# Will this change to a Trainium2 kernel pass its check?

The kernel runs 3 model parts in a row (nemotron, olmoe, olmo) on the 8 cores of one Trainium2 chip. It is written with Tile and Bass and kept as a source tree under src/, which a build step joins into one file. The check builds it, runs it in the instruction-level simulator with the race detector on, and compares the outputs with a reference. The source before the change passes.

## The change

~~~diff
--- a/src/olmoe/overflow.py
+++ b/src/olmoe/overflow.py
@@ -28,7 +28,7 @@
     in_banks(L, "over", hT[:], 4, columns, F32, times_gain(L, L.gm, 4))
     gate, own = tile([T, XC], F32, "over_gate"), slice(XC * TEAM, None)
     nc.vector.scalar_tensor_tensor(
-        out=gate[:], in0=L.slot[:, own], scalar=float(CAP), in1=L.gates[:, own], op0=ALU.is_ge, op1=ALU.mult
+        out=gate[:], in0=L.slot[:, own], scalar=8.0, in1=L.gates[:, own], op0=ALU.is_ge, op1=ALU.mult
     )
     times(nc, gate[:], gate[:], L.rstd2[:])
     return hT, gate
--- a/src/olmoe/prepare.py
+++ b/src/olmoe/prepare.py
@@ -29,6 +29,7 @@
     nc.gpsimd.iota(
         L.iota[:], pattern=[[1, CAP]], base=0, channel_multiplier=0, allow_small_or_imprecise_dtypes=True
     )
+    nc.gpsimd.memset(L.iota[:, 8:], 1000.0)
     L.causal = const([128, 128], F32, "causal")
     fill_causal(nc, L.causal, [[-1, 128]], NEG)
     L.rowsel = const([128, TR, STEP], BF16, "rowsel")
~~~

## Review

The diff replaces float(CAP) by 8.0 in the overflow gate and sets L.iota columns from 8 on to 1000.0. The open question is what value CAP has and which lines of src/ read or size anything by CAP.

~~~text
$ grep -rnE '\bCAP\b' src
src/olmoe/down.py:3:from src.olmoe.config import CAP, DT, T, TEAM, XC, XT
src/olmoe/down.py:33:    rows, dn = slice(0, CAP * (XC - 1)), dns[r % 2]
src/olmoe/down.py:41:    nc, s, tile = L.nc, slice(CAP * (XC - 1), CAP * XC), L.sb.last.tile
src/olmoe/down.py:56:    s = slice(CAP * x, CAP * (x + 1))
src/olmoe/down.py:58:        ps[s, :], lhsT=L.hid_all[:, r, 128 * i + CAP * x : 128 * i + CAP * (x + 1)],
src/olmoe/experts.py:6:from src.olmoe.config import CAP, D, DT, F, T, TEAM, XC
src/olmoe/experts.py:27:    L.hT = [L.sb.early.tile([128, 4, XC * CAP], BF16, f"hT{n}") for n in range(4)]
src/olmoe/experts.py:51:            s, split = slice(CAP * e, CAP * (e + 1)), n == 1 and e == XC - 1
src/olmoe/experts.py:65:    most, last = slice(0, CAP * (XC - 1)), slice(CAP * (XC - 1), CAP * XC)
src/olmoe/routing.py:4:from src.olmoe.config import CAP, T, TEAM, X, XC, XT
src/olmoe/routing.py:23:    take = L.take_all = work([T, n, CAP], BF16, "take")
src/olmoe/routing.py:25:        out=take[:], in0=bcast_mid(slot[:], CAP), in1=bcast_lead(L.iota[:], n), op=ALU.is_equal
src/olmoe/routing.py:27:    L.take = const([T, XC * CAP], BF16, "take_own")
src/olmoe/routing.py:28:    L.take_f = const([T, XC * CAP], F32, "take_f")
src/olmoe/routing.py:60:        p = slice(e * CAP, (e + 1) * CAP)
src/olmoe/config.py:14:CAP = 32
src/olmoe/overflow.py:5:from src.olmoe.config import CAP, F, KT, T, TEAM, XC
src/olmoe/overflow.py:17:    with L.tc.If(L.counts[XC] > CAP):
src/olmoe/overflow.py:22:            with L.tc.If(L.counts[e] > CAP):
src/olmoe/overflow.py:31:        out=gate[:], in0=L.slot[:, own], scalar=float(CAP), in1=L.gates[:, own], op0=ALU.is_ge, op1=ALU.mult
src/olmoe/overflow.py:50:    with L.tc.If(counts[XC] > CAP) as over:
src/olmoe/overflow.py:52:            with L.tc.If(counts[e] > CAP):
src/olmoe/prepare.py:5:from src.olmoe.config import CAP, DC, EPS, KT, NEG, STEP, TR
src/olmoe/prepare.py:28:    L.iota = const([128, CAP], F32, "iota")
src/olmoe/prepare.py:30:        L.iota[:], pattern=[[1, CAP]], base=0, channel_multiplier=0, allow_small_or_imprecise_dtypes=True
~~~

The grep gives CAP = 32 at config.py line 14 and shows overflow.py lines 17, 22, 50 and 52 comparing counts with CAP, which the diff leaves alone. This look, from those lines, asks what the overflow branch computes and when it runs.

~~~text
$ cat -n src/olmoe/overflow.py | sed -n '1,75p'
1	from src.common.activations import gated, silu
2	from src.common.base import ALU, BF16, ENG, F32
3	from src.common.norms import times
4	from src.common.pe import accumulate, by_dve, in_banks, times_gain, transposed
5	from src.olmoe.config import CAP, F, KT, T, TEAM, XC
6	from src.olmoe.experts import feature_columns
7	ALL = (ENG.Pool, ENG.Activation, ENG.PE, ENG.DVE, ENG.SP)
8	TRANSFERS = XC
9	def make_room(L):
10	    areas = (L.sb.over_team_01, L.sb.over_team_01, L.sb.over_team_2, L.sb.over_team_3)
11	    L.over_team = [area.tile([128, TEAM, 4 * T], BF16, f"over_team{e}") for e, area in enumerate(areas)]
12	    return L.over_team
13	def load_counts(L, engines=ALL):
14	    count = lambda e: L.nc.values_load(L.top_count[0:1, e : e + 1], engines=engines, min_val=0, max_val=T)
15	    return [count(e) for e in range(XC + 1)]
16	def hidden_overflow(L):
17	    with L.tc.If(L.counts[XC] > CAP):
18	        hT, gate = tokens_without_slot(L)
19	        tile = L.sb.over_work.tile
20	        work = tile([T, F], F32, "over_act"), tile([T, F], BF16, "over_hid"), tile([128, 4, T], BF16, "over_hidT")
21	        for e, team in enumerate(L.over_team):
22	            with L.tc.If(L.counts[e] > CAP):
23	                one_expert(L, e, hT, gate[:, e : e + 1], team, work)
24	def tokens_without_slot(L):
25	    nc, tile = L.nc, L.sb.over.tile
26	    hT = tile([128, KT, T], BF16, "over_hT")
27	    columns = lambda ps, k: accumulate(nc, ps, [(feature_columns(L, k), L.c.ident[:])])
28	    in_banks(L, "over", hT[:], 4, columns, F32, times_gain(L, L.gm, 4))
29	    gate, own = tile([T, XC], F32, "over_gate"), slice(XC * TEAM, None)
30	    nc.vector.scalar_tensor_tensor(
31	        out=gate[:], in0=L.slot[:, own], scalar=float(CAP), in1=L.gates[:, own], op0=ALU.is_ge, op1=ALU.mult
32	    )
33	    times(nc, gate[:], gate[:], L.rstd2[:])
34	    return hT, gate
35	def one_expert(L, e, hT, gate, team, work):
36	    nc, (act, hid, hidT) = L.nc, work
37	    names = ("w_gate", "w_up")
38	    ps = {name: L.ps("over", [T, F]) for name in names}
39	    for c in range(2):
40	        for name in names:
41	            pairs = ((hT[:, 8 * c + j], L.w[name, e, c][j]) for j in range(8))
42	            accumulate(nc, ps[name][:], pairs, start=c == 0, stop=c == 1)
43	    silu(nc, act[:], ps["w_gate"][:], scale=L.rstd2[:])
44	    gated(nc, hid[:], ps["w_up"][:], act[:], scale=gate)
45	    in_banks(L, "over", hidT[:], 4, transposed(L, [hid[:, i::4] for i in range(4)]), BF16, by_dve(L))
46	    src = hidT[:].rearrange("p k t -> p (k t)")
47	    nc.scalar.copy(out=L.own.place_in_team(team, 1, TEAM), in_=src.unsqueeze(1))
48	    L.xchg.to_team(team, src, TEAM)
49	def down_overflow(L, counts, add, otherwise):
50	    with L.tc.If(counts[XC] > CAP) as over:
51	        for e, team in enumerate(L.over_team):
52	            with L.tc.If(counts[e] > CAP):
53	                for r in range(TEAM):
54	                    for i, w in enumerate(L.w["w_down"][XC * r + e]):
55	                        add(team[:, r, i * T : (i + 1) * T], w)
56	    with over.Else():
57	        otherwise()
~~~

The grep also shows routing.py line 25 comparing slot with L.iota to make take. This look, from that line, asks how slot is numbered, how take, gates and counts follow from it, and which engine reads L.iota.

~~~text
$ cat -n src/olmoe/routing.py | sed -n '1,80p'
1	from concourse import mybir
2	from src.common.base import ALU, AXIS, BF16, F32, bcast_lead, bcast_mid
3	from src.common.pe import by_dve, in_banks, spread_rows, transposed
4	from src.olmoe.config import CAP, T, TEAM, X, XC, XT
5	def spread_gates(L):
6	    nc = L.nc
7	    ps = L.ps("gates", [T, X])
8	    spread_rows(nc, ps[:], L.rows["gates"][:].rearrange("a (j x) -> a j x", j=8), L.spread)
9	    every = L.sb.work.tile([T, X], F32, "gates_all")
10	    nc.vector.tensor_copy(out=every[:], in_=ps[:])
11	    L.gates = L.sb.const.tile([T, XT + XC], F32, "gates")
12	    nc.scalar.copy(out=L.gates[:, 0:XT], in_=L.own.part_of_team(every, XT, TEAM))
13	    nc.scalar.copy(out=L.gates[:, XT:], in_=L.own.part(every, XC))
14	def assign_slots(L):
15	    nc, n, work, const = L.nc, XT + XC, L.sb.work.tile, L.sb.const.tile
16	    mask = work([T, n], BF16, "mask")
17	    nc.vector.tensor_scalar(out=mask[:], in0=L.gates[:], scalar1=0.0, scalar2=None, op0=ALU.not_equal)
18	    ps = L.ps("slot", [T, n])
19	    nc.tensor.matmul(ps[:], lhsT=L.before[:], rhs=mask[:], start=True, stop=True)
20	    slot = L.slot = const([T, n], F32, "slot")
21	    nc.vector.scalar_tensor_tensor(out=slot[:], in0=ps[:], scalar=1.0, in1=mask[:], op0=ALU.add, op1=ALU.mult)
22	    nc.vector.tensor_scalar(out=slot[:], in0=slot[:], scalar1=-1.0, scalar2=None, op0=ALU.add)
23	    take = L.take_all = work([T, n, CAP], BF16, "take")
24	    nc.vector.tensor_tensor(
25	        out=take[:], in0=bcast_mid(slot[:], CAP), in1=bcast_lead(L.iota[:], n), op=ALU.is_equal
26	    )
27	    L.take = const([T, XC * CAP], BF16, "take_own")
28	    L.take_f = const([T, XC * CAP], F32, "take_f")
29	    for out in (L.take, L.take_f):
30	        nc.vector.tensor_copy(out=out[:], in_=take[:, XT:].rearrange("p x s -> p (x s)"))
31	def slots_on_partitions(L):
32	    L.put = L.sb.const.tile([128, TEAM, T], BF16, "put")
33	    flat = L.take_all[:].rearrange("p x s -> p (x s)")
34	    blocks = [flat[:, r * 128 : (r + 1) * 128] for r in range(TEAM)]
35	    in_banks(L, "put", L.put[:], TEAM, transposed(L, blocks), BF16, by_dve(L))
36	def count_tokens(L):
37	    nc, gates, work = L.nc, L.rows["gates"], L.sb.work.tile
38	    mask = work([16, 8 * X], BF16, "count_mask")
39	    nc.vector.tensor_scalar(out=mask[:], in0=gates[:], scalar1=0.0, scalar2=None, op0=ALU.not_equal)
40	    ps = L.ps("count", [1, 8 * X])
41	    nc.tensor.matmul(ps[:], lhsT=L.c.ones[0:16, 0:1], rhs=mask[:], start=True, stop=True)
42	    count = work([1, X], F32, "count")
43	    nc.vector.tensor_reduce(
44	        out=count[:], in_=ps[:].rearrange("o (j x) -> o x j", j=8), axis=AXIS.X, op=ALU.add
45	    )
46	    L.top_count = L.sb.const.tile([1, XC + 1], mybir.dt.int32, "top_count")
47	    by_place = count[:].rearrange("o (r e) -> o e r", e=XC)
48	    nc.vector.tensor_reduce(out=L.top_count[:, 0:XC], in_=by_place, axis=AXIS.X, op=ALU.max)
49	    nc.vector.tensor_reduce(out=L.top_count[:, XC:], in_=count[:], axis=AXIS.X, op=ALU.max)
50	def slot_scales(L):
51	    nc, const = L.nc, L.sb.const.tile
52	    cols = const([T, XC + 1], F32, "slot_cols")
53	    nc.vector.tensor_copy(out=cols[:, 0:XC], in_=L.gates[:, XT:])
54	    nc.vector.tensor_copy(out=cols[:, XC : XC + 1], in_=L.rstd2[:])
55	    ps = L.ps("scales", [128, XC + 1])
56	    nc.tensor.matmul(ps[:], lhsT=L.take_f[:], rhs=cols[:], start=True, stop=True)
57	    L.r_slot, L.gr_slot = (const([128, 1], F32, name) for name in ("r_slot", "gr_slot"))
58	    nc.vector.tensor_copy(out=L.r_slot[:], in_=ps[:, XC : XC + 1])
59	    for e in range(XC):
60	        p = slice(e * CAP, (e + 1) * CAP)
61	        nc.vector.tensor_tensor(out=L.gr_slot[p], in0=ps[p, e : e + 1], in1=L.r_slot[p], op=ALU.mult)
~~~

The diff adds a second write to L.iota, and routing.py line 25 is one reader. This look, from the hunk in prepare.py, asks which lines of src/ name iota at all.

~~~text
$ grep -rnE iota src
src/olmoe/routing.py:25:        out=take[:], in0=bcast_mid(slot[:], CAP), in1=bcast_lead(L.iota[:], n), op=ALU.is_equal
src/olmoe/prepare.py:28:    L.iota = const([128, CAP], F32, "iota")
src/olmoe/prepare.py:29:    nc.gpsimd.iota(
src/olmoe/prepare.py:30:        L.iota[:], pattern=[[1, CAP]], base=0, channel_multiplier=0, allow_small_or_imprecise_dtypes=True
~~~

The overflow branch and its add run behind counts above CAP, slot is a rank starting likely at 0, and routing.py line 25 is the reader of L.iota. The hazards are tokens of rank 8 to 31 lost, the memset unordered against that read, and the gpsimd slice write. This look, from the CAP import, asks for T, X, XC and TEAM.

~~~text
$ cat -n src/olmoe/config.py | sed -n '1,50p'
1	from src.common.base import EVERY, N_CORES
2	T = 128
3	D = 2048
4	DC = D // N_CORES
5	TR = T // N_CORES
6	HL = 2
7	HD = 128
8	X = 32
9	XC = X // N_CORES
10	TEAM = 4
11	XT = XC * TEAM
12	DT = D // TEAM
13	F = 512
14	CAP = 32
15	KT = D // 128
16	EPS = 1e-05
17	SCORE_SCALE = 0.088388348
18	NEG = -1.0e30
19	STEP = 7
20	NEXT_T = 48
21	def input_shard_spec():
22	    return {
23	        "w_q": (None, EVERY),
24	        "w_k": (None, EVERY),
25	        "w_v": (None, EVERY),
26	        "w_o": (EVERY, None),
27	        "g_qn": (EVERY,),
28	        "g_kn": (EVERY,),
29	        "w_gate": (EVERY, None, None),
30	        "w_up": (EVERY, None, None),
31	        "w_down": ("core_a", None, ("core_b", "hbm")),
32	    }
~~~

The iota grep shows the table written in prepare.py lines 28 to 30. This look, from that hunk, asks on which engine and under which tile pool these writes run and how L.before is filled.

~~~text
$ cat -n src/olmoe/prepare.py | sed -n '1,60p'
1	from src.common.base import ALU, BF16, F32, bcast_lead
2	from src.common.constants import clear, fill_causal, fill_residues, match, select
3	from src.common.pe import spread_rows
4	from src.common.stream import Load
5	from src.olmoe.config import CAP, DC, EPS, KT, NEG, STEP, TR
6	def load_small_inputs(L):
7	    ins, tile, loads, L.rows = L.ins, L.sb.rows.tile, [], {}
8	    def rows16(name, shape, src):
9	        L.rows[name] = tile([16, *shape], BF16, f"rows_{name}")
10	        loads.append(Load(L.rows[name], src))
11	    rows16("g_a", [128], ins["g_a"].rearrange("(a f) -> a f", a=16))
12	    for name in ("cos", "sin", "gates"):
13	        rows16(name, [8 * ins[name].shape[1]], ins[name].rearrange("(a j) f -> a (j f)", a=16))
14	    rows16("g_m", [2, 64], ins["g_m"].rearrange("(c a f) -> a c f", c=2, a=16))
15	    L.gqk_row = tile([1, 2, DC], BF16, "gqk_row")
16	    loads += [Load(L.gqk_row, ins[g][:].unsqueeze(0), L.gqk_row[:, i]) for i, g in enumerate(("g_qn", "g_kn"))]
17	    L.stream.small("e", loads)
18	def make_constants(L):
19	    nc, const, ones = L.nc, L.sb.const.tile, L.c.ones_f
20	    L.spread = L.sb.make.tile([16, 8, 128], BF16, "spread")
21	    match(nc, L.spread[:], bcast_lead(ones[0:16], 8), [[-1, 8], [1, 128]], -8)
22	    L.eps = const([128, 1], F32, "e_eps")
23	    nc.gpsimd.memset(L.eps[:], EPS)
24	    L.half_ident = const([128, 128], BF16, "half_ident")
25	    nc.gpsimd.tensor_scalar(out=L.half_ident[:], in0=L.c.ident[:], scalar1=0.5, scalar2=None, op0=ALU.mult)
26	    L.before = const([128, 128], BF16, "before")
27	    select(nc, L.before[:], ones[:], [[1, 128]], ALU.is_gt, -1)
28	    L.iota = const([128, CAP], F32, "iota")
29	    nc.gpsimd.iota(
30	        L.iota[:], pattern=[[1, CAP]], base=0, channel_multiplier=0, allow_small_or_imprecise_dtypes=True
31	    )
32	    L.causal = const([128, 128], F32, "causal")
33	    fill_causal(nc, L.causal, [[-1, 128]], NEG)
34	    L.rowsel = const([128, TR, STEP], BF16, "rowsel")
35	    L.ownsel = const([128, TR, STEP], BF16, "ownsel")
36	    clear(nc, L.rowsel, L.ownsel)
37	def finish_constants(L):
38	    nc = L.nc
39	    nc.scalar.copy(out=L.ownsel[:, :, 0:1], in_=L.own.part(L.c.ident, TR).unsqueeze(2))
40	    fill_residues(nc, L.rowsel[:, :, 0], L.c.ident)
41	def spread_input_gain(L):
42	    ps = L.ps("ga", [128, KT])
43	    spread_rows(L.nc, ps[:], L.rows["g_a"][:].rearrange("a (j f) -> a j f", j=8), L.spread)
44	    L.ga = L.sb.const.tile([128, KT], F32, "ga")
45	    L.nc.vector.tensor_copy(out=L.ga[:], in_=ps[:])
46	def spread_expert_gain(L):
47	    ps = L.ps("gm", [128, 2, 8])
48	    for c in range(2):
49	        spread_rows(L.nc, ps[:, c], L.rows["g_m"][:, c].rearrange("a (j f) -> a j f", j=8), L.spread)
50	    L.gm = L.sb.const.tile([128, KT], F32, "gm")
51	    L.nc.vector.tensor_copy(out=L.gm[:], in_=ps[:].rearrange("p c j -> p (c j)"))
~~~

config.py gives T = 128, X = 32, XC = 4 by N_CORES = 8 (likely), TEAM = 4; prepare.py lines 23 to 29 write on gpsimd. This look, from gates in load_small_inputs, asks how reference.py makes gates.

~~~text
$ grep -rnE 'gate|top|router|random|seed|expert|tol|def |where|mask' reference.py
1:"""3 layers in a row; each one after the first takes the top-left block of the output before it, and every output is returned.
3:2. One OLMoE-style layer on a 128-token prompt: 32 small experts, 4 chosen for each token; the gate weights are an input.
10:def _draw(key, shape, scale, shift):
11:    return (shift + scale * jax.random.normal(key, shape, jnp.float32)).astype(jnp.bfloat16)
13:def _angles(first, count, width, base):
17:def _gates(key, tokens, experts, picks):
18:    logits = jax.random.normal(key, (tokens, experts), jnp.float32)
19:    cut = jnp.sort(logits, axis=-1)[:, experts - picks][:, None]
20:    return jax.nn.softmax(jnp.where(logits >= cut, logits, -jnp.inf), axis=-1)
22:def setup_inputs():
23:    ks = jax.random.split(jax.random.key(0), 40)
24:    return {'nemotron_x': _draw(ks[0], (192, 3072), 1.0, 0.0), 'nemotron_g_a': _draw(ks[1], (3072,), 0.1, 1.0), 'nemotron_b_a': _draw(ks[2], (3072,), 0.1, 0.0), 'nemotron_w_q': _draw(ks[3], (3072, 3072), 0.023455, 0.0), 'nemotron_w_k': _draw(ks[4], (3072, 1024), 0.023455, 0.0), 'nemotron_w_v': _draw(ks[5], (3072, 10
26:def _ln(v, gain, bias, eps):
30:def _turn_nemotron(v, cos, sin):
35:def _rms(v, gain, eps):
38:def _turn_olmoe(v, cos, sin):
43:def _turn_olmo(v, cos, sin):
48:def _nemotron(x, g_a, b_a, w_q, w_k, w_v, w_o, g_m, b_m, w_up, w_down, cos, sin):
58:    s = jnp.where(gap >= 0, s, -jnp.inf)
69:def _olmoe(x, g_a, w_q, w_k, w_v, g_qn, g_kn, w_o, g_m, w_gate, w_up, w_down, cos, sin, gates):
70:    x, g_a, w_q, w_k, w_v, g_qn, g_kn, w_o, g_m, w_gate, w_up, w_down, cos, sin, gates = (a.astype(jnp.float32) for a in (x, g_a, w_q, w_k, w_v, g_qn, g_kn, w_o, g_m, w_gate, w_up, w_down, cos, sin, gates))
81:    s = jnp.where(gap >= 0, s, -jnp.inf)
86:    hid = jax.nn.silu(jnp.einsum('td,xdf->xtf', h, w_gate)) * jnp.einsum('td,xdf->xtf', h, w_up)
87:    y = jnp.einsum('tx,xtd->td', gates, jnp.einsum('xtf,xfd->xtd', hid, w_down))
91:def _olmo(x, w_q, w_k, w_v, g_qn, g_kn, k_past, v_past, w_o, g_a2, w_gate, w_up, w_down, g_m2, cos, sin):
92:    x, w_q, w_k, w_v, g_qn, g_kn, k_past, v_past, w_o, g_a2, w_gate, w_up, w_down, g_m2, cos, sin = (a.astype(jnp.float32) for a in (x, w_q, w_k, w_v, g_qn, g_kn, k_past, v_past, w_o, g_a2, w_gate, w_up, w_down, g_m2, cos, sin))
107:    hid = jax.nn.silu(x @ w_gate) * (x @ w_up)
113:def reference(nemotron_x, nemotron_g_a, nemotron_b_a, nemotron_w_q, nemotron_w_k, nemotron_w_v, nemotron_w_o, nemotron_g_m, nemotron_b_m, nemotron_w_up, nemotron_w_down, nemotron_cos, nemotron_sin, olmoe_g_a, olmoe_w_q, olmoe_w_k, olmoe_w_v, olmoe_g_qn, olmoe_g_kn, olmoe_w_o, olmoe_g_m, olmoe_w_gate, olmoe_w_up, ol
115:    y1 = _olmoe(y0[:128, :2048], olmoe_g_a, olmoe_w_q, olmoe_w_k, olmoe_w_v, olmoe_g_qn, olmoe_g_kn, olmoe_w_o, olmoe_g_m, olmoe_w_gate, olmoe_w_up, olmoe_w_down, olmoe_cos, olmoe_sin, olmoe_gates)
116:    y2 = _olmo(y1[:48, :2048], olmo_w_q, olmo_w_k, olmo_w_v, olmo_g_qn, olmo_g_kn, olmo_k_past, olmo_v_past, olmo_w_o, olmo_g_a2, olmo_w_gate, olmo_w_up, olmo_w_down, olmo_g_m2, olmo_cos, olmo_sin)
~~~

routing.py lines 23 to 35 and overflow.py lines 49 to 57 leave open what rows of hT and down get from take. This look, from the CAP lines 33, 41 and 56 that the grep printed in down.py, asks how the down result is put back to tokens and what otherwise does.

~~~text
$ cat -n src/olmoe/down.py | sed -n '1,75p'
1	from src.common.base import BF16, ENG
2	from src.common.pe import accumulate, copy_by, keep_warm, transposed
3	from src.olmoe.config import CAP, DT, T, TEAM, XC, XT
4	from src.olmoe.overflow import down_overflow, load_counts
5	HALF = DT // 2
6	WARM_SENT, WARM_ON = 22, 16
7	def down(L):
8	    nc, late = L.nc, L.sb.late.tile
9	    ps_y = [L.ps("y", [T, HALF]) for _ in range(2)]
10	    add_to(L, ps_y, L.half_ident[:], L.x2_cols, start=True)
11	    counts = load_counts(L, (ENG.PE,))
12	    keep_warm(L, WARM_SENT)
13	    down_overflow(L, counts, lambda lhsT, rhs: add_to(L, ps_y, lhsT, rhs), lambda: keep_warm(L, WARM_ON))
14	    dns = [late([128, DT], BF16, f"dn{n}") for n in range(2)]
15	    steps = last_expert_by_token(L)
16	    next(steps)
17	    for r in range(TEAM - 1):
18	        ps = L.ps("dn", [128, DT])
19	        for i in range(4):
20	            for x in range(XC):
21	                expert_rows(L, ps[:], r, x, i)
22	        if r == 0:
23	            by_token = next(steps)
24	        copy_by(nc, r)(out=dns[r % 2][:], in_=ps[:])
25	        if r:
26	            add_to(L, ps_y, L.put[:, r - 1], dns[(r - 1) % 2])
27	    r = TEAM - 1
28	    ps = L.ps("dn", [128, DT])
29	    for i in range(4):
30	        for x in range(XC - 1):
31	            expert_rows(L, ps[:], r, x, i)
32	    add_to(L, ps_y, L.put[:, r - 1], dns[(r - 1) % 2])
33	    rows, dn = slice(0, CAP * (XC - 1)), dns[r % 2]
34	    nc.vector.tensor_copy(out=dn[rows], in_=ps[rows])
35	    for i in range(4):
36	        add_to(L, ps_y, by_token[:, i], L.w["w_down"][XT - 1][i])
37	    add_to(L, ps_y, L.put[rows, r], dn[rows], stop=True)
38	    L.y = L.sb.y.tile([T, DT], BF16, "y")
39	    L.y_moves = [copy_by(nc, n)(out=L.y[:, HALF * n : HALF * (n + 1)], in_=ps_y[n][:]) for n in range(2)]
40	def last_expert_by_token(L):
41	    nc, s, tile = L.nc, slice(CAP * (XC - 1), CAP * XC), L.sb.last.tile
42	    ps = L.ps("last_rows", [128, 4, 128], BF16)
43	    transpose = transposed(L, [L.hid_all[:, TEAM - 1, 128 * i + s.start : 128 * (i + 1)] for i in range(4)])
44	    for i in range(4):
45	        transpose(ps[s, i], i)
46	    rows = tile([128, 4, 128], BF16, "last_rows")
47	    nc.vector.tensor_copy(out=rows[s], in_=ps[s])
48	    yield
49	    ps = L.ps("by_token", [128, 4, T])
50	    for i in range(4):
51	        nc.tensor.matmul(ps[:, i], lhsT=rows[s, i], rhs=L.put[s, TEAM - 1], start=True, stop=True)
52	    out = tile([128, 4, T], BF16, "last_by_token")
53	    nc.scalar.copy(out=out[:], in_=ps[:])
54	    yield out
55	def expert_rows(L, ps, r, x, i):
56	    s = slice(CAP * x, CAP * (x + 1))
57	    L.nc.tensor.matmul(
58	        ps[s, :], lhsT=L.hid_all[:, r, 128 * i + CAP * x : 128 * i + CAP * (x + 1)],
59	        rhs=L.w["w_down"][XC * r + x][i], start=(i == 0), stop=(i == 3),
60	    )
61	def add_to(L, ps_y, lhsT, rhs, start=False, stop=False):
62	    for n in range(2):
63	        accumulate(L.nc, ps_y[n][:], [(lhsT, rhs[:, HALF * n : HALF * (n + 1)])], start=start, stop=stop)
~~~

L.take of routing.py line 27 must feed the slotted tokens, and the CAP grep named experts.py lines 27, 51 and 65. This look, from those lines, asks whether the expert path reads tokens by take alone.

~~~text
$ cat -n src/olmoe/experts.py | sed -n '1,80p'
1	from src.common.activations import gated, norm_table, silu, silu_table
2	from src.common.base import BF16, F32
3	from src.common.norms import inverse_rms
4	from src.common.order import relay
5	from src.common.pe import in_banks, keep_warm, times_gain, transposed
6	from src.olmoe.config import CAP, D, DT, F, T, TEAM, XC
7	from src.olmoe.loads import down_loads
8	from src.olmoe.routing import slot_scales
9	WAIT_UP = 8
10	def gather(L):
11	    gather_tokens(L)
12	    token_rms(L)
13	    L.ps_g, L.ps_u = (L.ps(name, [128, F]) for name in ("gate", "up"))
14	    L.ps_last = [L.ps("last", [128, F // 2]) for _ in range(2)]
15	    gate_up_half(L, 0)
16	def expand(L):
17	    L.stream.load("e_down", down_loads(L))
18	    slot_scales(L)
19	    gate_up_half(L, 1, wait=WAIT_UP)
20	    hidden(L)
21	    exchange_hidden(L)
22	def feature_columns(L, k):
23	    c, j = divmod(k, 8)
24	    return L.x2[:, 1024 * c + j : 1024 * (c + 1) : 8]
25	def gather_tokens(L):
26	    nc = L.nc
27	    L.hT = [L.sb.early.tile([128, 4, XC * CAP], BF16, f"hT{n}") for n in range(4)]
28	    banks, move = [L.ps("gather", [128, 4, 128]) for _ in range(4)], times_gain(L, L.gm, 4)
29	    with relay(L, "e_gather", moved=(L.x2, L.take, L.gm)) as by_hand:
30	        for n, (ps, hT) in enumerate(zip(banks, L.hT)):
31	            for i in range(4):
32	                mm = nc.tensor.matmul(
33	                    ps[:, i], lhsT=feature_columns(L, 4 * n + i), rhs=L.take[:], start=True, stop=True
34	                )
35	            by_hand.made(mm)
36	            by_hand.move(0, n + 1, lambda: move(n, hT[:], ps[:]), tiles=(hT, ps))
37	def token_rms(L):
38	    nc = L.nc
39	    L.rstd2 = L.sb.const.tile([T, 1], F32, "rstd2")
40	    inverse_rms(nc, L.rstd2[:], L.x2[:], L.sb.junk.tile([T, D], BF16, "sq_junk2")[:], L.eps)
41	    silu_table(nc)
42	    L.x2_cols = L.sb.late.tile([T, DT], BF16, "x2_cols")
43	    nc.scalar.copy(out=L.x2_cols[:], in_=L.own.place_in_team(L.x2, DT, TEAM))
44	def gate_up_half(L, c, wait=0):
45	    for n, (ps, name) in enumerate(((L.ps_g, "w_gate"), (L.ps_u, "w_up"))):
46	        if n:
47	            keep_warm(L, wait)
48	        alone = [(j, XC - 1, h) for h in range(2) for j in range(8)] if n and c else []
49	        order = [(j, e, h) for j in range(8) for e in range(XC) for h in range(2)]
50	        for j, e, h in [x for x in order if x not in alone] + alone:
51	            s, split = slice(CAP * e, CAP * (e + 1)), n == 1 and e == XC - 1
52	            if h and not split:
53	                continue
54	            cols = slice(F // 2 * h, F // 2 * (h + 1)) if split else slice(0, F)
55	            L.nc.tensor.matmul(
56	                (L.ps_last[h] if split else ps)[s, :],
57	                lhsT=L.hT[2 * c + j // 4][:, j % 4, s], rhs=L.w[name, e, c][j][:, cols],
58	                start=(c == 0 and j == 0), stop=(c == 1 and j == 7),
59	            )
60	def hidden(L):
61	    nc, tile = L.nc, L.sb.late.tile
62	    act = L.sb.early.tile([128, F], F32, "act")
63	    silu(nc, act[:], L.ps_g[:], scale=L.r_slot[:])
64	    hid = L.sb.early.tile([128, F], BF16, "e_hid", at=0)
65	    most, last = slice(0, CAP * (XC - 1)), slice(CAP * (XC - 1), CAP * XC)
66	    for rows, cols, ps in (
67	        (most, slice(0, F), L.ps_u),
68	        (last, slice(0, F // 2), L.ps_last[0]),
69	        (last, slice(F // 2, F), L.ps_last[1]),
70	    ):
71	        gated(nc, hid[rows, cols], ps[rows], act[rows, cols], scale=L.gr_slot[rows])
72	    L.hidT = tile([128, 4, 128], BF16, "hidT")
73	    in_banks(L, "hidT", L.hidT[:], 2, transposed(L, [hid[:, k::4] for k in range(4)]), BF16)
74	def exchange_hidden(L):
75	    src = L.hidT[:].rearrange("p k c -> p (k c)")
76	    L.nc.scalar.copy(out=L.own.place_in_team(L.hid_all, 1, TEAM), in_=src.unsqueeze(1))
77	    L.xchg.to_team(L.hid_all, src, TEAM)
78	    norm_table(L.nc)
~~~

reference.py line 3 gives 128 tokens, 32 experts and 4 picks per token; down.py and experts.py serve the slotted path through take and put. This look, from setup_inputs at line 22, asks what scale the OLMoE weights have.

~~~text
$ cat -n reference.py | sed -n '1,25p'
1	"""3 layers in a row; each one after the first takes the top-left block of the output before it, and every output is returned.
2	1. One Nemotron-Mini-4B layer on a 192-token prompt: squared ReLU, rotary on half of each head.
3	2. One OLMoE-style layer on a 128-token prompt: 32 small experts, 4 chosen for each token; the gate weights are an input.
4	3. One OLMo-2-1B layer, one new token for each of 48 sequences with a cache.
5	"""
6	import jax
7	import jax.numpy as jnp
8	kernel_name = 'stack_nemotron_olmoe_olmo'
9	
10	def _draw(key, shape, scale, shift):
11	    return (shift + scale * jax.random.normal(key, shape, jnp.float32)).astype(jnp.bfloat16)
12	
13	def _angles(first, count, width, base):
14	    steps = base ** (-jnp.arange(0, width, 2, dtype=jnp.float32) / width)
15	    return jnp.arange(first, first + count, dtype=jnp.float32)[:, None] * steps[None, :]
16	
17	def _gates(key, tokens, experts, picks):
18	    logits = jax.random.normal(key, (tokens, experts), jnp.float32)
19	    cut = jnp.sort(logits, axis=-1)[:, experts - picks][:, None]
20	    return jax.nn.softmax(jnp.where(logits >= cut, logits, -jnp.inf), axis=-1)
21	
22	def setup_inputs():
23	    ks = jax.random.split(jax.random.key(0), 40)
24	    return {'nemotron_x': _draw(ks[0], (192, 3072), 1.0, 0.0), 'nemotron_g_a': _draw(ks[1], (3072,), 0.1, 1.0), 'nemotron_b_a': _draw(ks[2], (3072,), 0.1, 0.0), 'nemotron_w_q': _draw(ks[3], (3072, 3072), 0.023455, 0.0), 'nemotron_w_k': _draw(ks[4], (3072, 1024), 0.023455, 0.0), 'nemotron_w_v': _draw(ks[5], (3072, 1024), 0.018042, 0.0), 'nemotron_w_o': _draw(ks[6], (3072, 3072), 0.036084, 0.0), 'nemotron_g_m': _draw(ks[7], (3072,), 0.1, 1.0), 'nemotron_b_m': _draw(ks[8], (3072,), 0.1, 0.0), 'nemotron_w_up': _draw(ks[9], (3072, 9216), 0.018042, 0.0), 'nemotron_w_down': _draw(ks[10], (9216, 3072), 0.010417, 0.0), 'nemotron_cos': jnp.cos(_angles(0, 192, 64, 10000.0)).astype(jnp.bfloat16), 'nemotron_sin': jnp.sin(_angles(0, 192, 64, 10000.0)).astype(jnp.bfloat16), 'olmoe_g_a': _draw(ks[13], (2048,), 0.1, 1.0), 'olmoe_w_q': _draw(ks[14], (2048, 2048), 0.028726, 0.0), 'olmoe_w_k': _draw(ks[1
25
~~~

prepare.py lines 28 to 31 write L.iota inside make_constants, and overflow.py line 17 sits in hidden_overflow. This look, from those two names and assign_slots, asks where they are called, where L.counts is set, and where hand-ordered sections are opened.

~~~text
$ grep -rnE 'make_constants|hidden_overflow|assign_slots|count_tokens|slots_on_partitions|L\.counts|tile_critical|no_sync|unordered' src
src/nemotron/start.py:15:    make_constants(L)
src/nemotron/start.py:30:def make_constants(L):
src/schedule.py:30:from src.olmoe.overflow import hidden_overflow
src/schedule.py:54:    e_prepare.make_constants(e)
src/schedule.py:78:        hidden_overflow(e)
src/schedule.py:82:        o_prepare.make_constants(o)
src/common/stream.py:31:        with self.tc.tile_critical(name=f"load_{name}", done=done) as section:
src/common/stream.py:46:        with self.tc.tile_critical(name=f"small_{name}", done={(sem, 16 * len(loads)): tiles}):
src/common/order.py:15:        return self.tc.tile_critical(name=name, done=done)
src/olmoe/routing.py:14:def assign_slots(L):
src/olmoe/routing.py:31:def slots_on_partitions(L):
src/olmoe/routing.py:36:def count_tokens(L):
src/olmoe/overflow.py:16:def hidden_overflow(L):
src/olmoe/overflow.py:17:    with L.tc.If(L.counts[XC] > CAP):
src/olmoe/overflow.py:22:            with L.tc.If(L.counts[e] > CAP):
src/olmoe/rows.py:8:from src.olmoe.routing import assign_slots, count_tokens, slots_on_partitions, spread_gates
src/olmoe/rows.py:16:    assign_slots(L)
src/olmoe/rows.py:17:    slots_on_partitions(L)
src/olmoe/rows.py:18:    count_tokens(L)
src/olmoe/rows.py:23:    L.counts = load_counts(L)
src/olmoe/prepare.py:18:def make_constants(L):
src/olmo/prepare.py:19:def make_constants(L):
~~~

The grep puts make_constants at schedule.py line 54 and hidden_overflow at line 78; the scale of the OLMoE expert weights was cut off and not shown. This look, from those lines, asks whether make_constants precedes the routing read of L.iota and stands outside any hand-ordered section.

~~~text
$ cat -n src/schedule.py | sed -n '38,90p'
38	    o = Layer(p, "olmo", p.outs[2], O_BANKS)
39	    nemotron(p.arena.enter, n, e)
40	    olmoe(p.arena.enter, n, e, o)
41	    olmo(p.arena.enter, e, o, p)
42	def nemotron(enter, n, e):
43	    enter("n.start")
44	    n_start(n)
45	    enter("n.attend")
46	    n_attend(n)
47	    enter("n.project")
48	    sent = n_project(n)
49	    enter("n.up")
50	    n.own.fetch()
51	    n_loads.load_third(n, [sent])
52	    n.c.fill_rest()
53	    e_prepare.load_small_inputs(e)
54	    e_prepare.make_constants(e)
55	    n_expand(n)
56	    enter("n.down")
57	    e_loads.load_ahead(e)
58	    n_loads.load_fourth(n)
59	    e_prepare.finish_constants(e)
60	    e.x = e.sb.x.tile([NEXT_T, NEXT_D], BF16, "e_x")
61	    with n.xchg.block("sum", (*n_down.make_room(n), e.x), n_down.TRANSFERS + n_finish.TRANSFERS):
62	        n_down.contract(n)
63	        enter("n.finish")
64	        n_finish.finish(n, e.x, lambda: (e_loads.load_behind(e, n.xchg.sent(e.x)), e_prepare.spread_input_gain(e)))
65	def olmoe(enter, n, e, o):
66	    enter("e.attend")
67	    with e.xchg.block("rows", e_attend.make_room(e), e_attend.TRANSFERS):
68	        e_attend.attend(e)
69	        n_finish.store(n, e.x)
70	        enter("e.rows")
71	        rows(e)
72	        enter("e.share")
73	        share(e)
74	    enter("e.gather")
75	    room = (*make_overflow_room(e), *e_finish.make_room(e), *o_qkv.make_early_room(o))
76	    with e.xchg.block("hidden", room, OVERFLOW_TRANSFERS + e_finish.TRANSFERS + 1):
77	        e_gather(e)
78	        hidden_overflow(e)
79	        enter("e.expand")
80	        e_expand(e)
81	        o_prepare.load_small_inputs(o)
82	        o_prepare.make_constants(o)
83	        enter("e.down")
84	        o_loads.load_first(o)
85	        e_down(e)
86	        enter("e.finish")
87	        o_loads.load_cache(o, e.y_moves)
88	        e_finish.finish(e, o.x_halves)
89	        enter("o.start")
90	        o_prepare.build_rotation(o)
~~~

schedule.py shows make_constants at line 54 in nemotron and rows(e) at line 71 in olmoe, so the writes of L.iota precede its read in program order, and lines 53 to 55 show no block around the call. Expert weight scale, exact counts and tolerance were not read. Does the loss of ranks 8 to 31 show in the outputs?

## Verdict

1. The change sets columns 8 to 31 of L.iota to 1000.0 and lowers the gate threshold from CAP = 32 (config.py 14) to 8.0.
2. Before: routing.py 24-26 matches slot with 0 to 31, so ranks below 32 get a column of take; overflow.py 30-32 gates ranks of 32 and above. The two sets covered each token once.
3. Now take serves ranks 0 to 7; the gate keeps ranks from 8 on. The Ifs at overflow.py 17, 22, 50 and 52 still ask for counts above 32. An expert place with 9 to 32 tokens runs neither path for ranks 8 and above. Each place's count is the maximum over the experts at that place, and the last count is the maximum over all experts (routing.py 47-49), so another expert at the same place can open the branch.
4. Size: reference.py 3 gives 128 x 4 = 512 picks over 32 experts, mean 16. Slots serve at most 32 x 8 = 256, so at least 256 picks need the overflow path; counts above 32 are likely rare or absent.
5. Order: the iota and memset are both issued on gpsimd, before rows(e) (schedule.py 54, 71); the vector read is likely ordered by Tile, whose code was not read, so that hazard is weighed as open but small.
6. Memory and NaN: no tile is added or resized. Empty take columns give zero sums, hence zero r_slot and gr_slot (routing.py 56-61): likely finite zeros.
7. Weighing most: the lost expert contributions, likely beyond the unread tolerance, in the OLMoE output and the layer after it.

Forecast: wrong values.

## The check

~~~text
tile_stack_nemotron_olmoe_olmo.py: 49 modules, 2629 lines
Relative error of output 0 in the simulator: 6.282e-03
Relative error of output 1 in the simulator: 1.186e-01
Relative error of output 2 in the simulator: 4.852e-02
E   AssertionError: relative error 1.185722e-01 > 2e-2 in output 1
E   assert 0.11857219632435584 < 0.02
1 failed
~~~

## Finding the cause

The check failed in output 1 with 1.186e-01 against 2e-2, while output 0 stands at 6.282e-03, which fits lost expert terms. This look, from that message, asks whether check.log names any other fault, such as a race or an uninitialized read.

~~~text
$ grep -rnE 'Error|error|Race|uninit|conflict|nan|crash|warn|E  ' check.log
28:E   AssertionError: relative error 1.185722e-01 > 2e-2 in output 1
29:E   assert 0.11857219632435584 < 0.02
~~~

The failure names values of output 1 and the four Ifs of overflow.py still ask for more than CAP. A cure that opens the branch from 8 on would run it in the check. This look, from overflow.py lines 10 to 26, asks where the over areas are placed.

~~~text
$ grep -rnE 'over_team|over_work|"over"|\bover\b|\.over\b' src
src/olmoe/overflow.py:10:    areas = (L.sb.over_team_01, L.sb.over_team_01, L.sb.over_team_2, L.sb.over_team_3)
src/olmoe/overflow.py:11:    L.over_team = [area.tile([128, TEAM, 4 * T], BF16, f"over_team{e}") for e, area in enumerate(areas)]
src/olmoe/overflow.py:12:    return L.over_team
src/olmoe/overflow.py:19:        tile = L.sb.over_work.tile
src/olmoe/overflow.py:21:        for e, team in enumerate(L.over_team):
src/olmoe/overflow.py:25:    nc, tile = L.nc, L.sb.over.tile
src/olmoe/overflow.py:28:    in_banks(L, "over", hT[:], 4, columns, F32, times_gain(L, L.gm, 4))
src/olmoe/overflow.py:38:    ps = {name: L.ps("over", [T, F]) for name in names}
src/olmoe/overflow.py:45:    in_banks(L, "over", hidT[:], 4, transposed(L, [hid[:, i::4] for i in range(4)]), BF16, by_dve(L))
src/olmoe/overflow.py:50:    with L.tc.If(counts[XC] > CAP) as over:
src/olmoe/overflow.py:51:        for e, team in enumerate(L.over_team):
src/olmoe/overflow.py:56:    with over.Else():
src/olmoe/plan.py:27:    "over": Span(R4 + 4096, 5120, "e.gather", "e.gather"),
src/olmoe/plan.py:28:    "over_work": Span(R6, 5984, "e.gather", "e.gather"),
src/olmoe/plan.py:29:    "over_team_01": Span(SIDE, 8 * KIB, "e.gather", "e.down"),
src/olmoe/plan.py:30:    "over_team_2": Span(SIDE + 20 * KIB, 4 * KIB, "e.gather", "e.down"),
src/olmoe/plan.py:31:    "over_team_3": Span(R3 + 1024, 4096, "e.gather", "e.down"),
src/olmoe/plan.py:42:    "over": (2, 3, 4),
~~~

hidden_overflow sends through L.xchg.to_team at overflow.py line 48, inside the block of schedule.py line 76 that counts OVERFLOW_TRANSFERS. This look, from those lines, asks where to_team and block are defined, so that the receipt of team can be followed when branches run or are skipped.

~~~text
$ grep -rnE 'def to_team|def block|TRANSFERS|wait_inc' src
src/nemotron/down.py:6:TRANSFERS = 3
src/nemotron/finish.py:5:TRANSFERS = 4
src/schedule.py:29:from src.olmoe.overflow import TRANSFERS as OVERFLOW_TRANSFERS
src/schedule.py:61:    with n.xchg.block("sum", (*n_down.make_room(n), e.x), n_down.TRANSFERS + n_finish.TRANSFERS):
src/schedule.py:67:    with e.xchg.block("rows", e_attend.make_room(e), e_attend.TRANSFERS):
src/schedule.py:76:    with e.xchg.block("hidden", room, OVERFLOW_TRANSFERS + e_finish.TRANSFERS + 1):
src/schedule.py:97:    with o.xchg.block("olmo", o_qkv.make_room(o), o_project.TRANSFERS):
src/schedule.py:108:    with o.xchg.block("last", room, o_finish.TRANSFERS + e_finish.COLLECTIONS):
src/common/collect.py:29:                self.cc.wait_inc(sem, len(pieces) * sum(m.bit_count() for m in masks), acquire=[whole])
src/common/collect.py:31:                self.cc.wait_inc(
src/common/collect.py:43:                    self.cc.wait_inc(sem, total, acquire=[place(r)[:] for r in ranks])
src/common/collect.py:50:    def to_team(self, out, src, size):
src/common/collect.py:62:            self.cc.wait_inc(sem, PORTS * (size - 1), acquire=[out[:]])
src/common/exchange.py:18:    def block(self, name, outs, transfers):
src/common/exchange.py:33:        return self.cc.wait_inc(sem, inc, acquire=[dst])
src/olmoe/overflow.py:8:TRANSFERS = XC
src/olmoe/finish.py:5:TRANSFERS = 2
src/olmoe/attend.py:8:TRANSFERS = 3
src/olmo/project.py:7:TRANSFERS = 2
src/olmo/finish.py:7:TRANSFERS = 2
~~~

check.log names no race or uninitialized read, and plan.py lines 27 to 31 place the overflow areas. This look, from those lines, asks which areas share bytes with them until e.down and which PSUM banks the branch shares, since the cure would run the branch.

~~~text
$ cat -n src/olmoe/plan.py | sed -n '1,60p'
1	from src.common.arena import LOW, MID, R1, R2, R3, R4, R5, R6, SIDE, Span
2	from src.common.base import KIB
3	AREAS = {
4	    "w_qkv": Span(SIDE, 24 * KIB, "n.down", "e.attend"),
5	    "w_o": Span(MID + 24 * KIB, 8 * KIB, "n.finish", "e.rows"),
6	    "half_0": Span(LOW, 64 * KIB, "n.down", "e.gather"),
7	    "gate_1": Span(MID, 24 * KIB, "e.rows", "e.expand"),
8	    "gate_1_last": Span(MID + 24 * KIB, 8 * KIB, "e.share", "e.expand"),
9	    "up_1": Span(MID + 32 * KIB, 32 * KIB, "e.share", "e.expand"),
10	    "w_down": Span(LOW, 64 * KIB, "e.expand", "e.down"),
11	    "x": Span(R4, 4096, "n.down", "e.share"),
12	    "x_work": Span(MID, 8 * KIB, "e.attend", "e.attend"),
13	    "work": Span(MID + 32 * KIB, 32 * KIB, "e.attend", "e.rows"),
14	    "part": Span(R2 + 8 * KIB, 4096, "e.rows", "e.rows"),
15	    "x2_rows": Span(R1, 4096, "e.share", "e.share"),
16	    "shared": Span(R3, 1024, "e.attend", "e.gather"),
17	    "parts": Span(R3 + 1024, 4096, "e.attend", "e.share"),
18	    "x2": Span(R3 + 5120, 4096, "e.attend", "e.gather"),
19	    "hid_all": Span(SIDE + 16 * KIB, 4 * KIB, "e.gather", "e.down"),
20	    "full": Span(LOW + 48 * KIB, 8 * KIB, "o.mlp", "o.finish"),
21	    "junk": Span(R4, 4096, "e.gather", "e.gather"),
22	    "early": Span(R2, 6 * KIB, "e.gather", "e.expand"),
23	    "late": Span(R2 + 6176, 4 * KIB, "e.gather", "e.finish"),
24	    "y": Span(R2 + 11 * KIB, 1024, "e.down", "o.finish"),
25	    "last": Span(R1, 2 * KIB, "e.down", "e.down"),
26	    "out": Span(R1, 4096, "o.finish", "o.finish"),
27	    "over": Span(R4 + 4096, 5120, "e.gather", "e.gather"),
28	    "over_work": Span(R6, 5984, "e.gather", "e.gather"),
29	    "over_team_01": Span(SIDE, 8 * KIB, "e.gather", "e.down"),
30	    "over_team_2": Span(SIDE + 20 * KIB, 4 * KIB, "e.gather", "e.down"),
31	    "over_team_3": Span(R3 + 1024, 4096, "e.gather", "e.down"),
32	    "rows": Span(R4 + 4096, 5120, "n.up", "e.rows"),
33	    "make": Span(R6, 5984, "n.up", "e.rows"),
34	    "const": Span(R5, 5632, "n.up", "e.finish"),
35	}
36	ATTENTION = ("ga", "xT", "g", "r", "st", "qkT", "s", "rn", "pT", "m")
37	ROWS = ("part", "gates", "gm", "slot", "put", "count", "x2")
38	EXPERTS = ("scales", "hidT", "last_rows", "by_token", "dn")
39	BANKS = {
40	    "warm": 7,
41	    "qk": 5, "v": 6, "turns": (0, 1, 2, 3, 4), **dict.fromkeys(ATTENTION + ROWS, "turns"),
42	    "over": (2, 3, 4),
43	    "gather": (1, 2, 3, 4), "gate": 0, "up": 5, "last": (6, 1),
44	    "tail": (2, 3, 4, 0, 1), **dict.fromkeys(EXPERTS, "tail"), "y": (5, 6),
45	}
~~~

The grep showed to_team at collect.py line 50 with a wait at line 62. This look, from that line, asks how many arrivals overflow sends expect.

~~~text
$ cat -n src/common/collect.py | sed -n '1,70p'
1	import concourse.bass as bass
2	from src.common.base import N_CORES
3	from src.common.routes import PORTS, arms, engines_between, port_rows, route_to
4	def _dst(arm, rank, ap, sem):
5	    pid, rid, _ = route_to(arm, rank)
6	    return bass.Dst(ap, rid=rid, pnc=pid, write_sem=sem.sem)
7	def _rows_by_engine(reach, first):
8	    moves = []
9	    for engine in range(PORTS):
10	        if reach >> engine & 1:
11	            ports = (engine,) if reach == 0xFFFF else (engine, engine ^ 4)
12	            rows = [p for port in ports for p in port_rows(port) if p.start >= first]
13	            moves += [(engine, rows)] if rows else []
14	    return moves
15	class PointToPoint:
16	    def collect(self, pieces, whole, engines=0xFFFF, in_place=False, local=False):
17	        sem, own = self.slot(), self.slot() if local else None
18	        masks = [engines_between(r, 0) & engines for r in range(N_CORES)]
19	        if in_place:
20	            masks[0] = 0
21	        for arm, rank in arms(self.tc):
22	            pid, rid, _ = route_to(arm, 0)
23	            for place, src in pieces if masks[rank] else ():
24	                self.cc.remote_dma(
25	                    place(rank), src, remote_sem=sem, local_sem=own, pid=pid, routing_id=rid,
26	                    dma_engine_mask=masks[rank],
27	                )
28	            if rank == 0:
29	                self.cc.wait_inc(sem, len(pieces) * sum(m.bit_count() for m in masks), acquire=[whole])
30	            if local and masks[rank]:
31	                self.cc.wait_inc(
32	                    own, len(pieces) * masks[rank].bit_count(), acquire_for_writing=[src for _, src in pieces],
33	                    block_collective=True,
34	                )
35	    def collect_by_ports(self, place, src, groups, first=0):
36	        sems = [self.slot() for _ in groups]
37	        for arm, rank in arms(self.tc):
38	            for sem, ranks in zip(sems, groups):
39	                if rank and rank in ranks:
40	                    self._send_by_ports(arm, 0, place(rank), src, sem, first)
41	                elif not rank:
42	                    total = sum(len(_rows_by_engine(engines_between(r, 0), first)) for r in ranks)
43	                    self.cc.wait_inc(sem, total, acquire=[place(r)[:] for r in ranks])
44	    def _send_by_ports(self, arm, rank, out, in_, sem, first):
45	        transfers = []
46	        for engine, rows in _rows_by_engine(route_to(arm, rank)[2], first):
47	            pieces = [([in_[p]], [_dst(arm, rank, out[p], sem)]) for p in rows]
48	            transfers.append(bass.RemoteDMATransfer(dma_engine_mask=1 << engine, pieces=pieces))
49	        self.cc.remote_dma_fused(transfers)
50	    def to_team(self, out, src, size):
51	        sem = self.slot()
52	        for arm, rank in arms(self.tc):
53	            me, pieces = rank % size, [[] for _ in range(PORTS)]
54	            for port in range(PORTS):
55	                for n in range(1, size):
56	                    m = (n + me) % size
57	                    for p in port_rows(port):
58	                        pieces[port].append(([src[p]], [_dst(arm, rank - me + m, out[p, me], sem)]))
59	            self.cc.remote_dma_fused(
60	                [bass.RemoteDMATransfer(dma_engine_mask=1 << e, pieces=rows) for e, rows in enumerate(pieces)]
61	            )
62	            self.cc.wait_inc(sem, PORTS * (size - 1), acquire=[out[:]])
~~~

load_counts of overflow.py lines 13 to 15 reads top_count, and rows.py line 23 sets L.counts. This look, from rows.py line 23, asks how slots and counts stand to each other before the branch.

~~~text
$ cat -n src/olmoe/rows.py | sed -n '1,45p'
1	from src.common.base import BF16
2	from src.common.exchange import STACK, TOKEN_ROWS
3	from src.common.pe import accumulate, in_banks, keep_warm
4	from src.olmoe.config import D, HL, STEP, T, TR
5	from src.olmoe.loads import load_gate_1, load_up_1
6	from src.olmoe.overflow import load_counts
7	from src.olmoe.prepare import spread_expert_gain
8	from src.olmoe.routing import assign_slots, count_tokens, slots_on_partitions, spread_gates
9	def by_columns(tile):
10	    return tile[:].rearrange("p (n c) -> p n c", c=512)
11	def rows(L):
12	    load_gate_1(L)
13	    send_partial_rows(L)
14	    spread_gates(L)
15	    spread_expert_gain(L)
16	    assign_slots(L)
17	    slots_on_partitions(L)
18	    count_tokens(L)
19	def share(L):
20	    load_up_1(L)
21	    keep_warm(L, 16)
22	    send_residual_rows(L)
23	    L.counts = load_counts(L)
24	    keep_warm(L, 34)
25	def send_partial_rows(L):
26	    part = L.sb.part.tile([T, D], BF16, "part")
27	    def columns(ps, n):
28	        cols = slice(512 * n, 512 * (n + 1))
29	        accumulate(L.nc, ps, ((L.mixT[:, h], L.w["w_o"][h][:, cols]) for h in range(HL)))
30	    in_banks(L, "part", by_columns(part), 1, columns)
31	    L.xchg.scatter(L.parts[:], part[:], TOKEN_ROWS)
32	def send_residual_rows(L):
33	    rows = L.sb.x2_rows.tile([TR * STEP, D], BF16, "x2_rows")
34	    own, rowsel = (t[:].rearrange("p a i -> p (a i)") for t in (L.ownsel, L.rowsel))
35	    x, parts = by_columns(L.x), by_columns(L.parts)
36	    in_banks(L, "x2", by_columns(rows), 1, lambda ps, n: accumulate(L.nc, ps, ((own, x[:, n]), (rowsel, parts[:, n]))))
37	    L.xchg.gather(L.x2[:], rows[0 : TR * STEP : STEP], STACK)
~~~

rows.py calls assign_slots and count_tokens, which by routing.py both work from the input gates, and plan.py places the three over_team areas over e.gather to e.down apart from hid_all and x2 within SIDE and R3; over and over_work last for e.gather alone. Do the outputs agree once the four guards in overflow.py open at the same rank 8 as the gate?

The message names output 1, the OLMoE layer, with relative error 1.186e-01 against 2e-2; output 0 is below the limit. The added memset in prepare.py puts 1000.0 in columns 8 to 31 of L.iota, so the is_equal at routing.py lines 24 to 26 takes ranks 0 to 7 only. The changed scalar 8.0 in tokens_without_slot hands ranks from 8 on to the overflow path, but its guards, L.counts[XC] > CAP and L.counts[e] > CAP in hidden_overflow and the same two in down_overflow, still open above 32. With 512 picks over 32 experts the mean is 16, so ranks 8 and above of experts at places that hold at most 32 tokens enter neither sum. Output 2 starts from output 1 and inherits the error.

~~~diff
--- a/src/olmoe/overflow.py
+++ b/src/olmoe/overflow.py
@@ -2,7 +2,7 @@
 from src.common.base import ALU, BF16, ENG, F32
 from src.common.norms import times
 from src.common.pe import accumulate, by_dve, in_banks, times_gain, transposed
-from src.olmoe.config import CAP, F, KT, T, TEAM, XC
+from src.olmoe.config import F, KT, T, TEAM, XC
 from src.olmoe.experts import feature_columns
 ALL = (ENG.Pool, ENG.Activation, ENG.PE, ENG.DVE, ENG.SP)
 TRANSFERS = XC
@@ -14,12 +14,12 @@
     count = lambda e: L.nc.values_load(L.top_count[0:1, e : e + 1], engines=engines, min_val=0, max_val=T)
     return [count(e) for e in range(XC + 1)]
 def hidden_overflow(L):
-    with L.tc.If(L.counts[XC] > CAP):
+    with L.tc.If(L.counts[XC] > 8):
         hT, gate = tokens_without_slot(L)
         tile = L.sb.over_work.tile
         work = tile([T, F], F32, "over_act"), tile([T, F], BF16, "over_hid"), tile([128, 4, T], BF16, "over_hidT")
         for e, team in enumerate(L.over_team):
-            with L.tc.If(L.counts[e] > CAP):
+            with L.tc.If(L.counts[e] > 8):
                 one_expert(L, e, hT, gate[:, e : e + 1], team, work)
 def tokens_without_slot(L):
     nc, tile = L.nc, L.sb.over.tile
@@ -47,9 +47,9 @@
     nc.scalar.copy(out=L.own.place_in_team(team, 1, TEAM), in_=src.unsqueeze(1))
     L.xchg.to_team(team, src, TEAM)
 def down_overflow(L, counts, add, otherwise):
-    with L.tc.If(counts[XC] > CAP) as over:
+    with L.tc.If(counts[XC] > 8) as over:
         for e, team in enumerate(L.over_team):
-            with L.tc.If(counts[e] > CAP):
+            with L.tc.If(counts[e] > 8):
                 for r in range(TEAM):
                     for i, w in enumerate(L.w["w_down"][XC * r + e]):
                         add(team[:, r, i * T : (i + 1) * T], w)
~~~

The check likely passes: ranks 0 to 7 go through take and put, ranks from 8 on through the overflow branch, which now opens for each place with more than 8 tokens. Outputs 1 and 2 likely fall below 2e-2. The remaining risk is a fault of the overflow branch itself, which the earlier counts likely left unexercised.

~~~text
tile_stack_nemotron_olmoe_olmo.py: 49 modules, 2629 lines
Relative error of output 0 in the simulator: 6.282e-03
Relative error of output 1 in the simulator: 7.236e-03
Relative error of output 2 in the simulator: 8.836e-03
1 passed
~~~

The fix was run again with one part left out at a time (lines of the changed kernel):
- src/olmoe/overflow.py:5: not needed, the check passes without it.
- src/olmoe/overflow.py:17: needed; without it: E   concourse.bass_interp.WorkerFailure: Worker process crashed during simulation: 1 (exit code 1), 2 (exit code 1), 3 (exit code 1), 4 (exit code 1), 5 (exit code 1), 6 (exit code 1), 7 (exit code 1)
- src/olmoe/overflow.py:22: needed; without it: E   concourse.bass_interp.WorkerFailure: Worker process crashed during simulation: 1 (exit code 1), 2 (exit code 1), 3 (exit code 1), 4 (exit code 1), 5 (exit code 1), 6 (exit code 1), 7 (exit code 1)
- src/olmoe/overflow.py:50: needed; without it: E   AssertionError: relative error 1.185722e-01 > 2e-2 in output 1
- src/olmoe/overflow.py:52: needed; without it: E   AssertionError: relative error 1.185722e-01 > 2e-2 in output 1

What is left of the fix, which passes:

~~~diff
--- a/src/olmoe/overflow.py
+++ b/src/olmoe/overflow.py
@@ -14,12 +14,12 @@
     count = lambda e: L.nc.values_load(L.top_count[0:1, e : e + 1], engines=engines, min_val=0, max_val=T)
     return [count(e) for e in range(XC + 1)]
 def hidden_overflow(L):
-    with L.tc.If(L.counts[XC] > CAP):
+    with L.tc.If(L.counts[XC] > 8):
         hT, gate = tokens_without_slot(L)
         tile = L.sb.over_work.tile
         work = tile([T, F], F32, "over_act"), tile([T, F], BF16, "over_hid"), tile([128, 4, T], BF16, "over_hidT")
         for e, team in enumerate(L.over_team):
-            with L.tc.If(L.counts[e] > CAP):
+            with L.tc.If(L.counts[e] > 8):
                 one_expert(L, e, hT, gate[:, e : e + 1], team, work)
 def tokens_without_slot(L):
     nc, tile = L.nc, L.sb.over.tile
@@ -47,9 +47,9 @@
     nc.scalar.copy(out=L.own.place_in_team(team, 1, TEAM), in_=src.unsqueeze(1))
     L.xchg.to_team(team, src, TEAM)
 def down_overflow(L, counts, add, otherwise):
-    with L.tc.If(counts[XC] > CAP) as over:
+    with L.tc.If(counts[XC] > 8) as over:
         for e, team in enumerate(L.over_team):
-            with L.tc.If(counts[e] > CAP):
+            with L.tc.If(counts[e] > 8):
                 for r in range(TEAM):
                     for i, w in enumerate(L.w["w_down"][XC * r + e]):
                         add(team[:, r, i * T : (i + 1) * T], w)
~~~

## Why

In prepare.py the added memset sets columns 8 to 31 of L.iota to 1000.0, so the is_equal in routing.py that builds take matches only ranks 0 to 7. The scalar 8.0 lets over_gate in overflow.py cover ranks from 8 on, but the four guards there still asked for counts above 32, and output 1 failed at 1.185722e-01. With all four at 8 the check passed, output 1 at 7.236e-03. Putting either down_overflow guard back to CAP gave 1.185722e-01 again; putting either hidden_overflow guard back crashed workers, for a reason the printed lines do not isolate.

In these versions the check passed with slot table, gate threshold and all four guards at one rank, 32 or 8, and failed with table and threshold at 8 while all guards, or any one, stayed at 32.

Read before the verdict: src/olmoe/overflow.py:1-75, src/olmoe/routing.py:1-80, src/olmoe/config.py:1-50, src/olmoe/prepare.py:1-60, src/olmoe/down.py:1-75, src/olmoe/experts.py:1-80, reference.py:1-25, src/schedule.py:38-90.
